# Will this change to a Trainium2 kernel pass its check?

The kernel runs 3 model parts in a row (gemma, jetmoe, whisper) on the 8 cores of one Trainium2 chip. It is written with Tile and Bass and kept as a source tree under src/, which a build step joins into one file. The check builds it, runs it in the instruction-level simulator with the race detector on, and compares the outputs with a reference. The source before the change passes.

## The change

~~~diff
--- a/src/common/plan.py
+++ b/src/common/plan.py
@@ -31,8 +31,10 @@
 }
 DENSE = {"w": (110592, 24576), "hid": (143232, 11264), "x": (188416, 19712)}
 WHISPER = {
-    "remote": (0, 32768),
-    "first": (32768, 57344),
+    "remote": (24576, 32768),
+    "first": (57344, 16384),
+    "second": (0, 24576),
+    "third": (73728, 16384),
     "memT": (90112, 15360),
     "late": (106496, 28672),
     "early": (135168, 8064),
@@ -46,7 +48,7 @@
     "gain": (2, 3), "y": (2, 3), "row_y": 1, "row_x": 1, "sum_y": 0, "sum_x": 6, "x1T": 0, "r2": 6,
     "w_gate": (4, 2), "w_up": (5, 3),
     "w_gate_piped": (0, 2, 4), "w_up_piped": (1, 3, 5),
-    "y2": (6, 5), "row_z": (0, 0, 0, 1), "sum_z": (7, 2, 7, 0),
+    "part": (6, 1, 5), "y2": (2, 2, 2, 7), "row_z": 0, "sum_z": (7, 7, 7, 0),
 }
 DOWN_BANKS = ((0, 3), (3, 3), (6, 3), (9, 3), (12, 2), (14, 2))
 CUT_BANKS = ({"vector": 0, "scalar": 1}, {"vector": 2, "scalar": 3}, {"vector": 4}, {"scalar": 5})
@@ -64,10 +66,11 @@
 }
 KV_BANKS = [2, 3, 4]
 KV_BANKS_BESIDE_SCORES = [6, 7]
-check_apart([JETMOE[r] for r in ("ws", "early", "late")], [GEMMA[r] for r in ("hid0", "h2", "wo")])
-check_apart([WHISPER[r] for r in ("first", "memT", "early")], [JETMOE[r] for r in ("recv", "ws", "keep")])
+FIRST = ("first", "second", "third")
+check_apart([JETMOE[r] for r in ("ws", "early", "late")], [GEMMA[r] for r in ("hid0", "h2", "hid3", "wo")])
+check_apart([WHISPER[r] for r in (*FIRST, "memT", "early")], [JETMOE[r] for r in ("recv", "ws", "keep")])
 check_apart([JETMOE[r] for r in ("mine0", "mine2")], [*DENSE.values(), *(WHISPER[r] for r in WHISPER)])
-check_apart([WHISPER[r] for r in ("remote", "first", "memT", "early")], DENSE.values())
+check_apart([WHISPER[r] for r in ("remote", *FIRST, "memT", "early")], DENSE.values())
 check_apart([JETMOE["x"], JETMOE["next"]], [*DENSE.values(), *(WHISPER[r] for r in WHISPER if r != "x")])
 assert GEMMA_Y == JETMOE["x"] and JETMOE["next"] == WHISPER["x"]
 
--- a/src/gemma/config.py
+++ b/src/gemma/config.py
@@ -8,6 +8,7 @@
 FF = 9216
 FC = FF // N_CORES
 NG = 3
+NF = 9
 EPS = 1e-6
 ROOT_D = 1.0 / 48.0
 CAP = 50.0
@@ -15,7 +16,8 @@
 BIG = 3.0e38
 def input_shard_spec():
     return {
-        **cut("w_q w_k w_v w_o w_gate w_up w_down", None, EIGHT),
+        **cut("w_q w_k w_v w_o w_gate w_up", None, EIGHT),
+        **cut("w_down", EIGHT, None),
         **cut("g_a2 g_m g_m2", EIGHT),
     }
 
--- a/src/gemma/loads.py
+++ b/src/gemma/loads.py
@@ -1,7 +1,7 @@
 import concourse.bass as bass
 from src.common.base import N_CORES, P
 from src.common.stream import in_steps, row, runs, tiles_of, whole
-from src.gemma.config import COLS, KD, NT
+from src.gemma.config import COLS, D, KD, NT
 from src.gemma.plan import gate_up_columns
 def rest(k, which):
     w, pieces = k.w_rest[which], []
@@ -43,13 +43,11 @@
         loads.append(main_rows(k, name, w, slice(384 * g, 384 * (g + 1)), 8))
     k.stream.load(f"ld_gu{g}", loads, after=after)
 def load_down(k, places):
-    rows = k.ins["w_down"].rearrange("(n i p) c -> n p i c", p=P, i=2)
-    loads = []
+    rows, loads = tiles_of(k.ins["w_down"]), []
     for region, count in places:
         for _ in range(count):
-            n = len(k.w_down) // 2
-            w = k.tile(region, f"w_down{n}", [P, 2, COLS])
-            k.w_down += [w[:, 0, :], w[:, 1, :]]
-            loads.append(whole(w, rows[n]))
+            n = len(k.w_down)
+            k.w_down.append(k.tile(region, f"w_down{n}", [P, D]))
+            loads.append(whole(k.w_down[n], rows[:, n, :]))
     k.stream.load(f"ld_down{len(k.w_down)}", loads)
 
--- a/src/gemma/mlp.py
+++ b/src/gemma/mlp.py
@@ -1,6 +1,7 @@
 from src.common.base import ACTF, ALU, N_CORES, P, SP, ts
-from src.common.matmul import accumulate, accumulate_in_parts
-from src.gemma.config import COLS, D, KD, NG
+from src.common.evacuate import copy
+from src.common.matmul import accumulate
+from src.gemma.config import COLS, D, KD, NF
 from src.gemma.norm import add_residual, scale, weigh
 def operands(k, name, g, t, j):
     f = P * (3 * g + j)
@@ -19,12 +20,11 @@
     nc.vector.tensor_tensor(out=gate[:], in0=ps["w_gate"][:], in1=r2, op=ALU.mult)
     nc.scalar.activation(out=gelu[:], in_=gate[:], func=ACTF.Gelu_apprx_tanh)
     nc.vector.tensor_tensor(out=up[:], in0=ps["w_up"][:], in1=r2, op=ALU.mult)
-    h = k.hid_mine[n % len(k.hid_mine)]
-    nc.vector.tensor_tensor(out=h[:], in0=gelu[:], in1=up[:], op=ALU.mult)
+    nc.vector.tensor_tensor(out=k.hid[t, g][:], in0=gelu[:], in1=up[:], op=ALU.mult)
 def gate_up_pipeline(k, g, t, n):
     nc, names = k.nc, ("w_gate", "w_up")
     ps = {name: k.bank(name + "_piped", [P, 3, P], turn=n) for name in names}
-    gate, gelu, up, h = k.gate, k.gelu[n % 2], k.up[n % 2], k.hid_mine[n % len(k.hid_mine)]
+    gate, gelu, up, h = k.gate, k.gelu[n % 2], k.up[n % 2], k.hid[t, g]
     pe, dve, act = range(3)
     read = [*(k.w_all[name, g] for name in names), *k.w_rest.values(), k.h_main[t], k.h_rest[t]]
     r2 = k.r2[:, t : t + 1, :].to_broadcast([P, 3, P])
@@ -44,16 +44,22 @@
         s.wait(nc.vector, activated, s.mark(scaled_up, dve, [ps["w_up"], k.r2]))
         hidden = nc.vector.tensor_tensor(out=h[:], in0=gelu[:], in1=up[:], op=ALU.mult)
         s.mark(hidden, dve, [gelu, up, h])
-def send_hidden(k, g, t, n):
-    k.ex_hid.gather(k.hid[t, g][:], k.hid_mine[n % len(k.hid_mine)][:])
-ORDER = [(g, r, j) for g in range(NG) for r in range(N_CORES) for j in range(3)]
-LAST_GROUP = (NG - 1) * N_CORES * 3
-SHARE_BEHIND, FINISH_BEHIND = 8, 60
-CUTS = ((LAST_GROUP,), (LAST_GROUP, LAST_GROUP + SHARE_BEHIND), (SHARE_BEHIND,), (SHARE_BEHIND, FINISH_BEHIND))
+FINISH_BEHIND, SUM_BEHIND, SHARE_BEHIND = 3, 5, 6
 def down(k, t):
+    part = k.y_part[t % 2]
+    for owner in range(N_CORES):
+        if owner in (FINISH_BEHIND, SUM_BEHIND, SHARE_BEHIND):
+            yield
+        ps = k.bank("part", [P, COLS], turn=N_CORES * t + owner)
+        cols = ts(owner, COLS)
+        last = accumulate(k.nc, ps[:], [(k.hid[t, n // 3][:, n % 3, :], k.w_down[n][:, cols]) for n in range(NF)])
+        if t == 0 and owner == 0:
+            k.hidden_used = last
+        copy(k.nc, ("vector", "scalar")[owner % 2], part[:, owner, :], ps[:])
+    k.ex_out.scatter(k.y_parts[t][:], part[:], "R p S c -> S p R c")
+def total(k, t):
     y = k.bank("y2", [P, COLS], turn=t)
-    pairs = [(k.hid[t, g][:, r, j, :], k.w_down[9 * r + 3 * g + j]) for g, r, j in ORDER]
-    yield from accumulate_in_parts(k.nc, y[:], pairs, CUTS[t])
+    accumulate(k.nc, y[:], [(k.const.ident[:], k.y_parts[t][:, r, :]) for r in range(N_CORES)])
     weigh(k, t, "z", y[:], k.g_m2[:], k.zg[t][:])
 def finish(k, t):
     add_residual(k, t, "z", k.y_mine[t][:], k.zg[t][:], k.x1[:, t, :])
@@ -61,7 +67,7 @@
 def send_residual(k, t):
     k.ex_out.gather(k.y_all[t][:], k.x1[:, t, :])
 def send_unscaled(k, t):
-    k.ex_out.gather(k.zg_all[:], k.zg[t][:])
+    k.ex_last.gather(k.zg_all[:], k.zg[t][:])
 def finish_here(k, t, first):
     y, zg = (tile[:].rearrange("p r c -> p (r c)") for tile in (k.y_all[t], k.zg_all))
     r = scale(k, t, "z")
--- a/src/gemma/order.py
+++ b/src/gemma/order.py
@@ -10,7 +10,7 @@
 from src.gemma.config import COLS, D, KD, NG, NT
 from src.gemma.loads import load_attention, load_columns, load_down, load_first_group, load_gate_up
 from src.gemma.mlp import (
-    down, finish, finish_here, gate_up, gate_up_pipeline, send_hidden, send_residual, send_unscaled, store,
+    down, finish, finish_here, gate_up, gate_up_pipeline, send_residual, send_unscaled, store, total,
 )
 from src.gemma.norm import make_gain, make_row_gain, share
 from src.gemma.oproj import mlp_input, mlp_scale, output_projection, residual
@@ -99,8 +99,8 @@
     residual(k, 2)
     share(k, 1, "x")
 def first_group(k):
-    k.free("hid0", "hid1", "hid2", "hid3")
-    k.hid = {(t, g): k.tile(f"hid{t}", f"hid{t}{g}", [P, N_CORES, 3, P]) for t in range(NT) for g in range(NG)}
+    k.free("hid3")
+    k.hid = {(t, g): k.tile("hid3", f"hid{t}{g}", [P, 3, P]) for t in range(NT) for g in range(NG)}
     s = [mlp_scale(k, t) for t in range(NT)]
     u = [gate_up(k, 0, t, t) for t in range(NT)]
     run(u[0], 1)
@@ -113,66 +113,62 @@
     mlp_input(k, 3)
     play((u[1], 1), s[0], u[0], (u[1], 1), (s[1], 1), (u[1], 1), s[1], u[1], (u[2], 3), (s[2], 1))
     k.ex.settle()
-    k.ex_hid = Exchange(k.net, [tile[:] for tile in k.hid.values()], sends=12, lanes=5, stream="hid")
     load_gate_up(k, 2, None)
     k.free("wo")
-    load_down(k, [("wo", 8)])
-    send_hidden(k, 0, 0, 0)
-    send_hidden(k, 0, 1, 1)
-    play((u[3], 1), s[2], u[2])
-    send_hidden(k, 0, 2, 2)
-    play((u[3], 1), (s[3], 1), (u[3], 1), s[3], u[3])
-    send_hidden(k, 0, 3, 3)
+    load_down(k, [("wo", 2)])
+    play((u[3], 1), s[2], u[2], (u[3], 1), (s[3], 1), (u[3], 1), s[3], u[3])
     k.free("w0")
-    load_down(k, [("w0", 21)])
+    load_down(k, [("w0", 5), ("hid3", 2)])
 def other_groups(k):
     for n in range(NT, NG * NT):
         g, t = divmod(n, NT)
-        if n >= len(k.hid_mine):
-            k.ex_hid.release(k.hid_mine[n % len(k.hid_mine)])
         gate_up_pipeline(k, g, t, n)
-        send_hidden(k, g, t, n)
         if n == 7:
-            k.free("w1")
-            load_down(k, [("w1", 7)])
             yield
 def output(k, first):
-    k.free("w2", "wr")
+    k.free("h2", "hid0", "w1", "w2", "wr")
     k.y_mine = [k.tile("w2", f"y_mine{t}", [P, COLS]) for t in range(NT - 1)]
     k.row["z"] = k.tile("w2", "row_z", [P, P], F32)
     k.y_all = [k.tile("w2", f"y{t}", [P, N_CORES, COLS], at=GEMMA_Y[0] - GEMMA["w2"][0] + t * 2 * D) for t in range(NT)]
-    k.zg = [k.tile("wr", f"zg{t}", [P, COLS], F32) for t in range(NT - 1)] + [k.tile("wr", "zg3", [P, COLS])]
-    k.zg_all = k.tile("wr", "zg_all", [P, N_CORES, COLS])
-    k.rows["z"] = k.tile("wr", "rows_z", [P, P], F32)
-    k.ex_out = Exchange(k.net, [tile[:] for tile in (*k.y_all, k.rows["z"], k.zg_all)], sends=9, lanes=9, stream="out")
+    places = (("w1", None), ("wr", None), ("hid0", None), ("h2", 8192))
+    k.y_parts = [k.tile(r, f"y_parts{t}", [P, N_CORES, COLS], at=at) for t, (r, at) in enumerate(places)]
+    k.y_part = [k.tile(r, f"y_part{n}", [P, N_CORES, COLS], at=at) for n, (r, at) in enumerate((("h2", 12800), ("wr", None)))]
+    k.zg = [k.tile("w1", f"zg{t}", [P, COLS], F32) for t in range(NT - 1)] + [k.tile("h2", "zg3", [P, COLS], at=17408)]
+    k.rows["z"] = k.tile("hid0", "rows_z", [P, P], F32)
+    written = [tile[:] for tile in (*k.y_parts, *k.y_all, k.rows["z"])]
+    k.ex_out = Exchange(k.net, written, sends=12, lanes=9, stream="out")
     products = [down(k, t) for t in range(NT)]
-    k.hidden_sent = next(products[0])
-    run(products[1], 1)
+    run(products[0])
     yield
-    run(products[0])
     for t in (1, 2, 3):
+        run(products[t], 1)
+        if t > 1:
+            finish(k, t - 2)
+        run(products[t], 1)
+        total(k, t - 1)
         run(products[t], 1)
         share(k, t - 1, "z")
         if t == 1:
-            k.ex_hid.settle()
             k.ex.settle()
         if t == 2:
             send_residual(k, 3)
         if t == 3:
-            finish(k, 0)
-            finish(k, 1)
             k.ex_out.release(k.x1)
+            k.free("wr")
+            k.zg_all = k.tile("wr", "zg_all", [P, N_CORES, COLS])
+            k.ex_last = Exchange(k.net, [k.zg_all[:]], sends=1, lanes=1, stream="last")
         yield
-        if t == 3:
-            run(products[t], 1)
-            finish(k, 2)
         run(products[t])
     yield
+    finish(k, 2)
+    yield
+    total(k, 3)
     share(k, 3, "z")
     send_unscaled(k, 3)
     yield
     yield from finish_here(k, 3, first)
     k.ex_out.settle()
+    k.ex_last.settle()
 def handed(k):
     return Handed([tile[:].rearrange("p r c -> p (r c)") for tile in k.y_all])
 
--- a/src/gemma/plan.py
+++ b/src/gemma/plan.py
@@ -19,7 +19,6 @@
     lay("keep", F32, sx=[P, NT], sx_eps=[P, NT], ra=[P, NT], r2=[P, NT, P], diag=[P, P], gate=[P, 3, P])
     lay("keep", F32, st=(2, [P, 8]), shares=(NT, [P, 8]), r=(NT, [P, 8]))
     lay("keep", x1T=(NT, [P, 2, P]), x1rT=(NT, [16, 2, P]), gelu=(2, [P, 3, P]), up=(2, [P, 3, P]))
-    lay("keep", hid_mine=(5, [P, 3, P]))
     k.row = {n: k.tile("keep", f"row_{n}", [P, P], F32) for n in "yx"}
     k.rows = {n: k.tile("keep", f"rows_{n}", [P, P], F32) for n in "yx"}
     k.w_rest = {name: k.tile("wr", f"{name}_rest", [P, 2, FC]) for name in ("w_gate", "w_up")}
--- a/src/jetmoe/config.py
+++ b/src/jetmoe/config.py
@@ -34,8 +34,8 @@
     + [(16, 3, 12, 4), (19, 2, 12, 4), (21, 1, 12, 4)]
 )
 SPENT_FROM = len(DOWN) - RING
-RING_PARTS = (0, 2, 6, RING, 2 * N_PIECES + len(DOWN))
-BESIDE = dict(dmas=4, flight=6)
+RING_AT = (3, 4, 5, 6, 7, 8, 0, 1, 2, 9, 10)
+RING_PARTS = (0, 6, 7, RING, 2 * N_PIECES + len(DOWN))
 COMPLETE = (9, 11, 14, 14)
 SEND_BEHIND = COMPLETE[1]
 FSJ = FSL // 16
--- a/src/jetmoe/loads.py
+++ b/src/jetmoe/loads.py
@@ -1,16 +1,16 @@
 import concourse.bass as bass
 from src.common.base import P, ts
 from src.common.stream import in_steps, runs, tiles_of, whole
-from src.jetmoe.config import BESIDE, DOWN, E, FSJ, N_PIECES, ND, OWN, PIECE, RING, RING_PARTS, TB
+from src.jetmoe.config import DOWN, E, FSJ, N_PIECES, ND, OWN, PIECE, RING_PARTS, TB
 def load_shared(k):
     slices = [in_steps(k.ws[:, n], runs(k.ins[name], ND), 4)[1] for n, name in enumerate(("w_sg", "w_su"))]
-    k.stream.load("shared", [([k.ws], slices[0] + slices[1])], flight=BESIDE["flight"])
+    k.stream.load("shared", [([k.ws], slices[0] + slices[1])])
 def load_shared_down(k):
     k.stream.load("shared_down", [whole(k.wsd, runs(k.ins["w_sd"], FSJ))])
 def load_routed(k, part, after=None):
     pieces = weight_pieces(k.ins)
     lo, hi = RING_PARTS[part], RING_PARTS[part + 1]
-    k.stream.load(f"routed{part}", [(k.ring, pieces[lo:hi])], after=after, **(BESIDE if hi < RING else {}))
+    k.stream.load(f"routed{part}", [(k.ring, pieces[lo:hi])], after=after)
 def load_small(k):
     nc, ins = k.nc, k.ins
     k.space.lay(k, "early", gT16=[P, ND], gates_own=[OWN, E])
--- a/src/jetmoe/order.py
+++ b/src/jetmoe/order.py
@@ -29,9 +29,10 @@
     place_tiles(k)
     load_small(k)
     load_shared(k)
+    load_routed(k, 0)
     make_constants(k)
 def prefetch(k, after):
-    load_routed(k, 0, after)
+    load_routed(k, 1, after)
     k.nc.scalar.preload_act_table(ACTF.Silu)
     make_zeros(k, "late")
 def receive(k, handed):
@@ -59,13 +60,14 @@
     between()
     transpose_half(k, b, 1, "scalar")
     gather_tile(k, b)
-def last_tiles(k):
+def third_tile(k):
     sum_squares(k, 0)
     gather_tile(k, 2)
     transpose_half(k, 2, 0, "vector")
     transpose_half(k, 2, 1, "scalar")
     sum_squares(k, 1)
     norm_scales(k, 0)
+def last_tile(k):
     gather_tile(k, 3)
     for b in (2, 3):
         sum_squares(k, b)
--- a/src/jetmoe/plan.py
+++ b/src/jetmoe/plan.py
@@ -3,7 +3,7 @@
 from src.common.sections import Signals
 from src.common.stream import Ring
 from src.jetmoe.config import (
-    batch_width, BATCHES, CAP, D, DSL, E, FSJ, FSL, N_BANKS, N_GROUPS, ND, NEXT_D, NF, OWN, PIECE, RING, STRIDE, T,
+    batch_width, BATCHES, CAP, D, DSL, E, FSJ, FSL, N_BANKS, N_GROUPS, ND, NEXT_D, NF, OWN, PIECE, RING_AT, STRIDE, T,
     TB,
 )
 MINE1 = 16384
@@ -24,7 +24,7 @@
     lay("keep", hs=(2, [P, FSL]), s_send=[P, TB, DSL], wsd=[P, FSJ, DSL])
     k.junk = k.tile("keep", "junk", [P, D], at=KEEP_JUNK)
     lay("early", gates=[P, TB, E])
-    k.ring = Ring(k.tc, [k.tile("ring", f"ring{i}", [P, PIECE]) for i in range(RING)])
+    k.ring = Ring(k.tc, [k.tile("ring", f"ring{i}", [P, PIECE], at=2 * PIECE * at) for i, at in enumerate(RING_AT)])
     lay("hs_all", hs_all=[P, FSJ, T])
     lay("next", x_next=[P, NEXT_D])
     k.y_recv = [k.tile("recv", f"y_recv{i}", [P, 2, batch_width(i)]) for i in batches]
--- a/src/schedule.py
+++ b/src/schedule.py
@@ -23,20 +23,20 @@
     run(mlp)
     jetmoe.route(j, 0)
     run(tail, 1)
-    jetmoe.prefetch(j, after=g.hidden_sent)
+    jetmoe.prefetch(j, after=g.hidden_used)
     jetmoe.receive(j, gemma.handed(g))
     for t in range(3):
         run(tail, 1)
-        if t == 0:
-            jetmoe.load_routed(j, 1)
-        else:
+        if t > 0:
             jetmoe.route(j, t)
     run(tail, 1)
     jetmoe.tile_ahead(j, 0, between=lambda: run(tail, 1))
     jetmoe.tile_ahead(j, 1)
     run(tail, 1)
+    jetmoe.third_tile(j)
+    run(tail, 1)
     jetmoe.load_routed(j, 2, after=g.last_sum)
-    jetmoe.last_tiles(j)
+    jetmoe.last_tile(j)
     run(tail)
     jetmoe.connect(j)
     for t in range(4):
--- a/src/whisper/loads.py
+++ b/src/whisper/loads.py
@@ -3,7 +3,8 @@
 from src.whisper.config import CW, D, IN_FLIGHT, LAST, LATE_IN_FLIGHT, NC, NF, NK, NM, UP
 def vectors(k):
     k.space.lay(k, "first", rowsA=[2, D], b_qkv=[1, 3, CW], b_ck=[1, 320])
-    k.space.lay(k, "first", rowsB=[4, D], rowsO=[3, CW], b_cv=[1, 320], b_cq=[1, CW], b_up=[1, UP])
+    k.space.lay(k, "first", rowsO=[3, CW], b_cv=[1, 320], b_cq=[1, CW], b_up=[1, UP])
+    k.space.lay(k, "second", rowsB=[4, D])
     def rows(tile, names):
         return [tile], [(tile[n : n + 1], row(k.ins[s][:])) for n, s in enumerate(names.split())]
     qkv = [k.b_qkv], [(k.b_qkv[:, n], row(k.ins["b_" + s][:])) for n, s in enumerate("qkv")]
@@ -15,10 +16,10 @@
     heads, own = (2, [P, 5, 320]), [P, NK, CW]
     first, rest = vectors(k)
     k.mem = [k.tile("first", "mem0", [P, D])]
-    k.space.lay(k, "first", w_ck=heads, w_qkv=(3, own))
-    k.mem += [k.tile("first", f"mem{f}", [P, D]) for f in range(1, NF)]
-    k.space.lay(k, "first", w_cv=heads, w_cq=own)
-    k.space.lay(k, "first", w_oO=[P, NC, CW], w_oC=[P, 2, CW])
+    k.space.lay(k, "first", w_ck=heads)
+    k.space.lay(k, "second", w_qkv=(3, own), w_oO=[P, NC, CW], w_oC=[P, 2, CW])
+    k.mem += [k.tile("second" if f < 4 else "third", f"mem{f}", [P, D]) for f in range(1, NF)]
+    k.space.lay(k, "third", w_cv=heads, w_cq=own)
     memr = tiles_of(ins["mem"])
     wck, wcv = runs(ins["w_ck"], NK), runs(ins["w_cv"], NK)
     wo = ins["w_o"][:, :].rearrange("(i r) c -> r i c", r=320)
--- a/src/whisper/order.py
+++ b/src/whisper/order.py
@@ -38,7 +38,7 @@
     rows_sent = yield
     load_frames(k, rows_sent)
     k.nc.scalar.preload_act_table_set("natural_log_exp_and_others")
-    make_zeros(k, "first")
+    make_zeros(k, "second")
     keep_warm(k, 9, 7)
     core_registers(k)
     constants(k)
--- a/src/whisper/vectors.py
+++ b/src/whisper/vectors.py
@@ -13,7 +13,7 @@
     nc.vector.memset(k.second[:, 1:2], 1.0)
     k.eps = k.tile("first", "eps", [P, 1], F32)
     nc.vector.memset(k.eps[:], EPS)
-    k.space.lay(k, "first", QA=[P, 120], QB=[P, 120], QC=[P, 120])
+    k.space.lay(k, "third", QA=[P, 120], QB=[P, 120], QC=[P, 120])
     for t in (k.QA, k.QB, k.QC):
         nc.vector.memset(t[:], 0.0)
 def more_constants(k):
@@ -29,7 +29,8 @@
     k.mark["cleared"] = k.nc.gpsimd.memset(k.OUT[:], 0.0)
 def row_tables(k):
     pool = k.nc.gpsimd
-    k.space.lay(k, "first", sel=[120, 2, 128], tok=[120, 2, T], tokC=[120, TC])
+    k.space.lay(k, "third", sel=[120, 2, 128], tok=[120, 2, T])
+    k.tokC = k.tile("first", "tokC", [120, TC])
     pool.memset(k.sel[:], 1.0)
     pool.memset(k.tok[:], 0.0)
     pool.memset(k.tokC[:], 0.0)
~~~

## Review

The diff moves regions of WHISPER, replaces the hidden exchange of gemma with partial sums and relocates tiles. The question for this file: what offsets and sizes do the GEMMA, JETMOE and WHISPER regions have, and which banks are assigned?

~~~text
$ cat -n src/common/plan.py | sed -n '1,80p'
1	from src.common.arena import check_apart
2	CONST = (210688, 2304)
3	GEMMA = {
4	    "h2": (0, 18432),
5	    "hid0": (18432, 18432),
6	    "hid1": (36864, 18432),
7	    "hid2": (55296, 18432),
8	    "hid3": (73728, 18432),
9	    "wo": (92160, 9216),
10	    "wr": (101376, 9216),
11	    "w0": (110592, 24576),
12	    "w1": (135168, 24576),
13	    "w2": (159744, 24576),
14	    "keep": (184320, 26368),
15	}
16	GEMMA_Y = (162176, 18432)
17	JETMOE = {
18	    "ring": (0, 90112),
19	    "hs_all": (90112, 11264),
20	    "mine2": (105472, 1024),
21	    "mine0": (159744, 1536),
22	    "xT": (110592, 16384),
23	    "recv": (126976, 8192),
24	    "rows": (135168, 8064),
25	    "ws": (143232, 11264),
26	    "early": (154496, 5248),
27	    "x": (162176, 18432),
28	    "late": (180608, 3712),
29	    "keep": (184320, 23808),
30	    "next": (208128, 2560),
31	}
32	DENSE = {"w": (110592, 24576), "hid": (143232, 11264), "x": (188416, 19712)}
33	WHISPER = {
34	    "remote": (0, 32768),
35	    "first": (32768, 57344),
36	    "memT": (90112, 15360),
37	    "late": (106496, 28672),
38	    "early": (135168, 8064),
39	    "wide": (143232, 15744),
40	    "work": (180608, 27520),
41	    "x": (208128, 2560),
42	}
43	GEMMA_BANKS = {
44	    "xT": (0, 1, 6), "rot": 7, "k": 2, "v": 3, "q": (4, 5),
45	    "scores": 6, "turned": 1, "mix": 7,
46	    "gain": (2, 3), "y": (2, 3), "row_y": 1, "row_x": 1, "sum_y": 0, "sum_x": 6, "x1T": 0, "r2": 6,
47	    "w_gate": (4, 2), "w_up": (5, 3),
48	    "w_gate_piped": (0, 2, 4), "w_up_piped": (1, 3, 5),
49	    "y2": (6, 5), "row_z": (0, 0, 0, 1), "sum_z": (7, 2, 7, 0),
50	}
51	DOWN_BANKS = ((0, 3), (3, 3), (6, 3), (9, 3), (12, 2), (14, 2))
52	CUT_BANKS = ({"vector": 0, "scalar": 1}, {"vector": 2, "scalar": 3}, {"vector": 4}, {"scalar": 5})
53	TURN_BANKS = ((6, 7), (6, 7), (0, 1), (4, 5))
54	SUM_BANKS = ({"vector": 2, "scalar": 3}, {"vector": 6, "scalar": 7}, {"vector": 6}, {"scalar": 7})
55	WHISPER_BANKS = {
56	    "b_qkv": 2, "columns": 5,
57	    "x_own": 3, "hT": (7, 5), "qk": 6, "v": 7, "qk_turned": 5, "qkc_turned": 7,
58	    "self_scores": (6, 5, 7), "self_P": 6, "self_mix": 5,
59	    "project": (5, 6), "gram": 7,
60	    "memT": (0, 1),
61	    "cq_rows": 0, "cq_gb": 5, "cq": 7, "cq_turned": 7, "cqc": 5,
62	    "scores": (0, 3), "P": (0, 1, 3, 4), "norm": 0, "mix": 2, "mix_c": 5,
63	    "up_gb": 4, "x2_turned": 7, "up": (0, 1, 2, 3, 4), "ln3": 6, "down": (7, 5, 0), "reduce": 4,
64	}
65	KV_BANKS = [2, 3, 4]
66	KV_BANKS_BESIDE_SCORES = [6, 7]
67	check_apart([JETMOE[r] for r in ("ws", "early", "late")], [GEMMA[r] for r in ("hid0", "h2", "wo")])
68	check_apart([WHISPER[r] for r in ("first", "memT", "early")], [JETMOE[r] for r in ("recv", "ws", "keep")])
69	check_apart([JETMOE[r] for r in ("mine0", "mine2")], [*DENSE.values(), *(WHISPER[r] for r in WHISPER)])
70	check_apart([WHISPER[r] for r in ("remote", "first", "memT", "early")], DENSE.values())
71	check_apart([JETMOE["x"], JETMOE["next"]], [*DENSE.values(), *(WHISPER[r] for r in WHISPER if r != "x")])
72	assert GEMMA_Y == JETMOE["x"] and JETMOE["next"] == WHISPER["x"]
~~~

The plan gives GEMMA hid3 at 73728 for 18432 bytes, h2 at 0, hid0 at 18432, and JETMOE ring over 0 to 90112, so ring pieces share bytes with the new partial tiles. Hazards to follow: early ring loads against live gemma tiles, reused hid3, exchange counts, banks 6, 1, 5, 2, 7, and zg_all placed in wr. Question: in which order do these steps run in the schedule?

~~~text
$ cat -n src/schedule.py | sed -n '1,80p'
1	from src.common.steps import run
2	from src.gemma import order as gemma
3	from src.jetmoe import order as jetmoe
4	from src.whisper import order as whisper
5	def run_layers(program):
6	    with program.tc.manual_schedule():
7	        g, j, w = gemma.Gemma(program), jetmoe.Jetmoe(program), whisper.Whisper(program)
8	        gemma.attention(g)
9	        gemma.first_group(g)
10	        gemma_to_jetmoe(g, j)
11	        jetmoe.before_routed(j)
12	        jetmoe.routed(j)
13	        jetmoe_to_whisper(j, w)
14	        whisper.self_attention(w)
15	        whisper.self_output(w)
16	        whisper.cross_attention(w)
17	        whisper.cross_mixing(w)
18	        whisper.cross_output(w, stores=lambda: jetmoe.collected(j))
19	def gemma_to_jetmoe(g, j):
20	    mlp, tail = gemma.other_groups(g), gemma.output(g, first=jetmoe.D)
21	    run(mlp, 1)
22	    jetmoe.begin(j)
23	    run(mlp)
24	    jetmoe.route(j, 0)
25	    run(tail, 1)
26	    jetmoe.prefetch(j, after=g.hidden_sent)
27	    jetmoe.receive(j, gemma.handed(g))
28	    for t in range(3):
29	        run(tail, 1)
30	        if t == 0:
31	            jetmoe.load_routed(j, 1)
32	        else:
33	            jetmoe.route(j, t)
34	    run(tail, 1)
35	    jetmoe.tile_ahead(j, 0, between=lambda: run(tail, 1))
36	    jetmoe.tile_ahead(j, 1)
37	    run(tail, 1)
38	    jetmoe.load_routed(j, 2, after=g.last_sum)
39	    jetmoe.last_tiles(j)
40	    run(tail)
41	    jetmoe.connect(j)
42	    for t in range(4):
43	        gemma.store(g, t)
44	    jetmoe.load_shared_down(j)
45	    jetmoe.load_routed(j, 3)
46	def jetmoe_to_whisper(j, w):
47	    head, tail = whisper.prepare(w), jetmoe.combine(j)
48	    run(head, 1)
49	    run(tail, 1)
50	    head.send(j.rows_sent)
51	    run(tail)
52	    run(head)
53	    jetmoe.fallback(j)
54	    whisper.connect(w, jetmoe.handed(j))
55	    jetmoe.open_root(j)
56	    w.drips += jetmoe.collections(j)
~~~

Question for this file: in which order do the gemma phases up to attention run and create exchanges?

~~~text
$ cat -n src/gemma/order.py | sed -n '1,80p'
1	from src.common.arena import Space
2	from src.common.base import F32, N_CORES, P
3	from src.common.exchange import Exchange
4	from src.common.handover import Handed
5	from src.common.matmul import keep_warm, make_zeros
6	from src.common.plan import GEMMA, GEMMA_BANKS, GEMMA_Y
7	from src.common.program import Layer
8	from src.common.steps import play, run
9	from src.gemma.attention import attend, make_mask
10	from src.gemma.config import COLS, D, KD, NG, NT
11	from src.gemma.loads import load_attention, load_columns, load_down, load_first_group, load_gate_up
12	from src.gemma.mlp import (
13	    down, finish, finish_here, gate_up, gate_up_pipeline, send_hidden, send_residual, send_unscaled, store,
14	)
15	from src.gemma.norm import make_gain, make_row_gain, share
16	from src.gemma.oproj import mlp_input, mlp_scale, output_projection, residual
17	from src.gemma.plan import place_tiles
18	from src.gemma.qkv import (
19	    input_scale, input_stats, load_tables, project_k, project_q, project_v, rotary_tables, rotate_k, transpose_x,
20	)
21	class Gemma(Layer):
22	    def __init__(self, program):
23	        super().__init__(program, "gemma", Space(program.arena, "gemma", GEMMA, GEMMA_BANKS))
24	        self.w_all, self.w_main, self.w_down = {}, {}, []
25	def prologue(k):
26	    place_tiles(k)
27	    early = [*k.k_raw, *k.v, *k.mixT, *k.rows.values(), *k.h_main, *k.h_rest]
28	    k.ex = Exchange(k.net, [tile[:] for tile in early], sends=24, lanes=6, stream="early")
29	    load_attention(k)
30	    load_first_group(k, "w_gate", None)
31	    k.const.make_ones()
32	    load_tables(k)
33	    load_columns(k)
34	    make_zeros(k, "w2")
35	    keep_warm(k, 9, 7)
36	    k.const.make_identity()
37	    make_mask(k)
38	    k.program.rank("gpsimd")
39	    k.ga = make_gain(k, "ga", k.ga_raw[:], [P, KD])
40	    k.const.make_identity32()
41	    transpose_x(k, 0, range(3), "vector")
42	    input_stats(k, 0)
43	    keep_warm(k, 4, 4)
44	    transpose_x(k, 1, (0, 1), "vector")
45	    transpose_x(k, 1, (2,), "scalar")
46	    input_stats(k, 1)
47	    input_scale(k, 0)
48	    project_k(k, 0)
49	    rot = [rotary_tables(k, u) for u in range(2)]
50	    run(rot[0], 1)
51	    keep_warm(k, 7, 4)
52	    project_v(k, 0)
53	    transpose_x(k, 2, (0, 1), "vector")
54	    transpose_x(k, 2, (2,), "scalar")
55	    run(rot[0])
56	    transpose_x(k, 3, (0, 1), "vector")
57	    transpose_x(k, 3, (2,), "scalar")
58	    input_stats(k, 2)
59	    input_stats(k, 3)
60	    rotate_k(k, 0)
61	    project_k(k, 1)
62	    input_scale(k, 1)
63	    project_v(k, 1)
64	    run(rot[1], 1)
65	    return rot[1]
66	def attention(k):
67	    attention_output(k, attend_tiles(k, prologue(k)))
68	def attend_tiles(k, rot1):
69	    q, a = ([stage(k, t) for t in range(NT)] for stage in (project_q, attend))
70	    play(q[0], rot1, (q[1], 1), (a[0], 1), q[1], (a[0], 1), (q[2], 1), (a[1], 1), a[0])
71	    rotate_k(k, 1)
72	    play(q[2], (a[1], 1), (q[3], 2), a[1], (a[2], 1), q[3], lambda: keep_warm(k, 4, 4), (a[2], 1), (a[3], 1), a[2])
73	    k.g_a2, k.g_m2 = make_row_gain(k, "g_a2", 0), make_row_gain(k, "g_m2", 1)
74	    k.gm = make_gain(k, "gm", k.gm_raw[:], [P, 2])
75	    k.gr = make_gain(k, "gr", k.gr_raw[:], [16, 2])
76	    keep_warm(k, 4, 4)
77	    return a[3]
78	def attention_output(k, last):
79	    o = [output_projection(k, t) for t in range(NT)]
80	    play((last, 1), (o[0], 1), last, o[0], (o[1], 1))
~~~

Question: how does Exchange use written tiles, sends and lanes?

~~~text
$ cat -n src/common/exchange.py | sed -n '1,80p'
1	import concourse.bass as bass
2	from concourse.kernels.custom_comms import collective
3	from src.common.base import ALL, ALU
4	from src.common.peers import Peers
5	RING = 51
6	EVERY_ENGINE = 16
7	class Net:
8	    def __init__(self, tc):
9	        self.tc, self.nc, self.peers, self.opened = tc, tc.nc, Peers(tc), 0
10	    def block(self, buffers, slots, stream):
11	        n = slots if self.opened else RING
12	        self.opened += 1
13	        return self.tc.collective(replica_groups=ALL, shared_outs=list(buffers), sems=n, stream=stream)
14	class Exchange:
15	    def __init__(self, net, buffers, sends, lanes, stream=None, tally=False):
16	        self.tc, self.nc, self.peers = net.tc, net.nc, net.peers
17	        self.block = net.block(buffers, sends + lanes, stream)
18	        self.cc = self.block.__enter__()
19	        slots = list(self.cc.sems)[-(sends + lanes) :]
20	        self.arrivals, self.lanes, self.tally = slots[:sends], slots[sends:], tally
21	        self.unread = []
22	        self.to_root = []
23	        self.at_root = []
24	    def _lane(self, wanted=True):
25	        if not wanted:
26	            return None
27	        lane = self.lanes.pop(0)
28	        self.lanes.append(lane)
29	        while not self.tally and any(u[0] is lane for u in self.unread):
30	            self._settle_oldest()
31	        return lane
32	    def _close(self):
33	        if self.block is not None:
34	            self.block.__exit__(None, None, None)
35	            self.block = None
36	    def _sent(self, lane, count, sources):
37	        self._close()
38	        if lane is not None:
39	            self.unread.append((lane, count, sources))
40	    @property
41	    def last_send(self):
42	        return self.cc.last_trigger
43	    def everyone(self, dst, src, announce=True, lane=True, **pattern):
44	        arrived, lane = self.arrivals.pop(0), self._lane(lane)
45	        how = {} if lane is None else {"local_sem": lane}
46	        inc = self.cc.remote_dma_broadcast_einops(dst, src, remote_sem=arrived, **how, **pattern)
47	        self._sent(lane, self.nc.gpsimd.remote_dma_broadcast_local_sem_inc, [src])
48	        if announce:
49	            self.announce((arrived, inc, [dst]))
50	        return arrived, inc, [dst]
51	    def scatter(self, dst, src, pattern, **how):
52	        return self.everyone(dst, src, rearrange=pattern, **how)
53	    def gather(self, dst, src):
54	        free = " ".join("abcd"[: len(src.shape) - 1])
55	        return self.everyone(dst, src, repeat=f"R p {free} -> S p R {free}")
56	    def announce(self, arrival):
57	        sem, inc, buffers = arrival
58	        self.cc.wait_inc(sem, inc, acquire=buffers)
59	    def _transfer(self, to, mask, pieces, arrived):
60	        pieces = [([src], [bass.Dst(dst, rid=to.rid, pnc=to.pnc, write_sem=arrived.sem)]) for dst, src in pieces]
61	        return bass.RemoteDMATransfer(dma_engine_mask=mask, pieces=pieces, alu_op=bass.HOSTGEN_ALU_COPY)
62	    def pair(self, moves):
63	        arrived, lane = self.arrivals.pop(0), self._lane()
64	        share = EVERY_ENGINE // len(moves(0))
65	        for arm, rank in self.peers.arms():
66	            transfers = []
67	            for n, (flip, pieces) in enumerate(moves(rank % 2)):
68	                to, mask = self.peers.reach(arm, rank ^ flip)
69	                mine = sum(1 << e for e in range(n * share, (n + 1) * share))
70	                assert mask & mine == mine, (arm.logical, mask)
71	                transfers.append(self._transfer(to, mine, pieces, arrived))
72	            self.cc.remote_dma_fused(transfers, local_sem=lane)
73	        every = [piece for parity in range(2) for _, pieces in moves(parity) for piece in pieces]
74	        self._sent(lane, EVERY_ENGINE, [src for _, src in every])
75	        self.announce((arrived, EVERY_ENGINE, [dst for dst, _ in every]))
76	    def root(self, pieces, buffers, lane=True, own=False, wait=True):
77	        arrived, lane = self.arrivals.pop(0), self._lane(lane)
78	        if lane is not None:
79	            self.to_root.append((lane, [src for _, src in pieces(0)]))
80	        for arm, rank in self.peers.arms():
~~~

Question for norm.py: which banks and tiles do share, scale, weigh and add_residual use?

~~~text
$ cat -n src/gemma/norm.py | sed -n '1,80p'
1	from src.common.base import ALU, F32, P
2	from src.common.matmul import spread_row
3	from src.common.norms import rsqrt_of_shares, share_column, square_sum
4	from src.gemma.config import COLS, EPS, ROOT_D
5	def make_gain(k, name, raw, shape):
6	    gain = k.tile("keep", name, shape, F32)
7	    k.nc.vector.tensor_scalar_add(gain[:], raw, 1.0)
8	    return gain
9	def make_row_gain(k, name, i):
10	    ps = k.bank("gain", [P, COLS], turn=i)
11	    spread_row(k.nc, ps[:], k.g2_raw[:, i, :], k.const)
12	    return make_gain(k, name, ps[:], [P, COLS])
13	def own_squares(k, values, total):
14	    square_sum(k.nc, k.junk[:, 0 : values.shape[1]], values, total, scale=ROOT_D)
15	def share(k, t, n):
16	    i, exchange = "yxz".index(n), k.ex_out if n == "z" else k.ex
17	    rows = k.rows[n][32 * t : 32 * t + 8, :]
18	    row = k.row[n][32 * t : 32 * t + 1, :]
19	    k.last_row = share_column(k, exchange, k.shares[t][:, i : i + 1], row, rows, f"row_{n}", turn=t)
20	def scale(k, t, n):
21	    eight, i = slice(32 * t, 32 * t + 8), "yxz".index(n)
22	    r = k.r[t][:, 2 * i : 2 * i + 2]
23	    return rsqrt_of_shares(k, k.rows[n][eight, :], k.const.ones32[eight, 0:1], r, EPS, f"sum_{n}", turn=t)
24	def weigh(k, t, n, y, gain, out):
25	    i = "yxz".index(n)
26	    own_squares(k, y, k.shares[t][:, i : i + 1])
27	    k.nc.vector.tensor_tensor(out=out, in0=y, in1=gain, op=ALU.mult)
28	def add_residual(k, t, n, out, y, x):
29	    k.nc.vector.scalar_tensor_tensor(out=out, in0=y, scalar=scale(k, t, n), in1=x, op0=ALU.mult, op1=ALU.add)
~~~

ex_out keeps unread sources until a lane comes round, or release or settle. New hazard: down(2) and down(3) overwrite y_part[0] and y_part[1], still sources of earlier scatters, with no release of them in the diff. Question: what exactly do release, settle and _settle_oldest wait for?

~~~text
$ cat -n src/common/exchange.py | sed -n '76,150p'
76	    def root(self, pieces, buffers, lane=True, own=False, wait=True):
77	        arrived, lane = self.arrivals.pop(0), self._lane(lane)
78	        if lane is not None:
79	            self.to_root.append((lane, [src for _, src in pieces(0)]))
80	        for arm, rank in self.peers.arms():
81	            to, mask = self.peers.reach(arm, 0)
82	            if rank or own:
83	                how = {} if lane is None else {"local_sem": lane}
84	                self.cc.remote_dma_fused([self._transfer(to, mask, pieces(rank), arrived)], **how)
85	            if not rank and wait:
86	                self._wait_at_root(arrived, own, mask, buffers)
87	        self._close()
88	        if not wait:
89	            self.at_root.append((arrived, own))
90	    def _wait_at_root(self, arrived, own, mask, buffers):
91	        increments = self.peers.root_increments + own * mask.bit_count()
92	        self.cc.wait_inc(arrived, increments, acquire=list(buffers))
93	    def root_arrived(self, buffers):
94	        for arm, rank in self.peers.arms():
95	            mask = self.peers.reach(arm, 0)[1]
96	            sent = [s for s, (_, own) in zip(self.to_root, self.at_root) if rank or own]
97	            for lane in {id(lane): lane for lane, _ in sent}.values():
98	                sources = [sources for other, sources in sent if other is lane]
99	                count = len(sources) * mask.bit_count()
100	                self.cc.wait_inc(lane, count, acquire_for_writing=sum(sources, []), block_collective=True)
101	            for arrived, own in () if rank else self.at_root:
102	                self._wait_at_root(arrived, own, mask, buffers)
103	        self.at_root, self.to_root = [], []
104	    def _settle_oldest(self):
105	        lane, count, sources = self.unread.pop(0)
106	        self.cc.wait_inc(lane, count, acquire_for_writing=sources, block_collective=True)
107	    def release(self, tile):
108	        while any(src.tensor.name == tile[:].tensor.name for u in self.unread for src in u[2]):
109	            self._settle_oldest()
110	    def settle(self):
111	        if self.tally and self.unread:
112	            sources = [src for u in self.unread for src in u[2]]
113	            self.unread = [(self.unread[0][0], sum(u[1] for u in self.unread), sources)]
114	        while self.unread:
115	            self._settle_oldest()
116	def sum_over_cores(tc, part, total):
117	    collective(tc, "AllReduce", ALU.add, ALL, ins=[part], outs=[total])
118	def gather_over_cores(tc, part, every):
119	    collective(tc, "AllGather", ALU.bypass, ALL, ins=[part], outs=[every])
~~~

Release and settle issue the GpSimd wait on the lane. Question: where does the library describe acquire_for_writing for the source tiles of a send?

~~~text
$ grep -rnE 'acquire_for_writing|may still read|source of (a|the) send' lib/concourse/tile.py
(library or docs, not printed)
~~~

Question: who must order a write of a source behind a send with local_sem?

~~~text
$ cat -n lib/concourse/tile.py | sed -n '596,675p'
(library or docs, not printed)
~~~

Norm.py showed that share for z sends through ex_out by share_column. Question for norms.py: how many sends does one share issue, and what does it read?

~~~text
$ cat -n src/common/norms.py | sed -n '1,50p'
1	from src.common.base import ACTF, ALU, AX, P
2	from src.common.evacuate import copy
3	from src.common.matmul import accumulate
4	def square_sum(nc, junk, values, total, scale=1.0):
5	    return nc.scalar.activation(out=junk, in_=values, func=ACTF.Square, scale=scale, accum_out=total)
6	def rsqrt_by_power(nc, out, x, const):
7	    exponent = const.minus_half[0 : x.shape[0]]
8	    if x.shape[1] > 1:
9	        exponent = exponent.to_broadcast(list(x.shape))
10	    return nc.gpsimd.tensor_tensor(out=out, in0=x, in1=exponent, op=ALU.pow)
11	def rsqrt_by_root(nc, out, root, x, scale, eps):
12	    nc.scalar.activation(root, x, ACTF.Sqrt, scale=scale, bias=eps)
13	    return nc.vector.reciprocal(out, root)
14	def rsqrt_by_log(nc, out, x, eps=None):
15	    bias = {} if eps is None else {"bias": eps}
16	    nc.scalar.activation(out=out, in_=x, func=ACTF.Ln, scale=1.0, **bias)
17	    return nc.scalar.activation(out=out, in_=out, func=ACTF.Exp, scale=-0.5)
18	def row_moments(nc, out, partial, x, width=512):
19	    parts = range(0, x.shape[1], width)
20	    for n, lo in enumerate(parts):
21	        nc.vector.bn_stats(out=partial[:, n, :], in_=x[:, lo : min(lo + width, x.shape[1])])
22	    return nc.vector.bn_aggr(out=out, in_=partial)
23	def share_column(k, exchange, column, row, rows, bank, turn=0):
24	    ps = k.bank(bank, [1, P], turn=turn)
25	    k.nc.tensor.matmul(ps[:], column, k.const.ident32[:], start=True, stop=True)
26	    last = copy(k.nc, "scalar", row, ps[:])
27	    exchange.everyone(rows, row, repeat="R p q -> S (R p) q")
28	    return last
29	def rsqrt_of_shares(k, rows, ones, scratch, eps, bank, turn=0):
30	    ps = k.bank(bank, [P, 1], turn=turn)
31	    k.last_sum = k.nc.tensor.matmul(ps[:], rows, ones, start=True, stop=True)
32	    k.nc.vector.tensor_scalar_add(scratch[:, 0:1], ps[:], eps)
33	    rsqrt_by_power(k.nc, scratch[:, 1:2], scratch[:, 0:1], k.const)
34	    return scratch[:, 1:2]
35	def share_moments(k, exchange, halves, width, st, junk, shares, bank):
36	    nc, tokens = k.nc, halves[0].shape[1]
37	    gram = k.bank(bank, [tokens, tokens + 1])
38	    for n, half in enumerate(halves):
39	        how = dict(stop=n == len(halves) - 1, skip_group_check=True)
40	        nc.tensor.matmul(gram[:, 0:tokens], lhsT=half, rhs=half, start=n == 0, **how)
41	        ones = k.const.ones[0 : half.shape[0], 0:1]
42	        nc.tensor.matmul(gram[:, tokens : tokens + 1], lhsT=half, rhs=ones, start=False, **how)
43	    nc.vector.scalar_tensor_tensor(
44	        out=junk, in0=gram[:, 0:tokens], scalar=1.0 / width, in1=k.const.ident32[:tokens, :tokens], op0=ALU.mult,
45	        op1=ALU.mult, accum_out=st[:, 1:2],
46	    )
47	    total = gram[:, tokens : tokens + 1]
48	    nc.vector.tensor_scalar(out=st[:, 0:1], in0=total, scalar1=-1.0 / width, scalar2=None, op0=ALU.mult)
49	    exchange.gather(shares, st)
50	def shared_moments(nc, tile, shares):
~~~

Lines 632 to 645 of tile.py leave the end of the source read of a send with local_sem to the kernel. Share sends one more source, and the first release in output stands at t == 3. Question: do route, receive or prefetch in jetmoe put any cross-core wait between scatter 0 and down(2)?

~~~text
$ cat -n src/jetmoe/order.py | sed -n '20,85p'
20	)
21	from src.jetmoe.plan import place_tiles
22	from src.jetmoe.route import make_constants, pick_mine, route_counts, route_positions, routing_products
23	from src.jetmoe.routed import gate_section, up_section, up_start_section
24	from src.jetmoe.shared import shared_activate, shared_gather_send, shared_products, shared_rows_exchange, shared_turn
25	class Jetmoe(Layer):
26	    def __init__(self, program):
27	        super().__init__(program, "jetmoe", Space(program.arena, "jetmoe", JETMOE, {}))
28	def begin(k):
29	    place_tiles(k)
30	    load_small(k)
31	    load_shared(k)
32	    make_constants(k)
33	def prefetch(k, after):
34	    load_routed(k, 0, after)
35	    k.nc.scalar.preload_act_table(ACTF.Silu)
36	    make_zeros(k, "late")
37	def receive(k, handed):
38	    k.x = handed.columns(D)
39	def route(k, step):
40	    if step == 0:
41	        route_counts(k)
42	        owned_mask(k)
43	        owner_totals(k)
44	        overflow_limits(k)
45	    elif step == 1:
46	        routing_products(k)
47	        route_positions(k)
48	        window_starts(k)
49	        overflow_counts(k)
50	        owned_positions(k)
51	        pick_mine(k)
52	        weigh_rows(k)
53	    else:
54	        overflow_flag(k)
55	        weigh_turn(k)
56	        load_slots_in_use(k)
57	def tile_ahead(k, b, between=lambda: None):
58	    transpose_half(k, b, 0, "vector")
59	    between()
60	    transpose_half(k, b, 1, "scalar")
61	    gather_tile(k, b)
62	def last_tiles(k):
63	    sum_squares(k, 0)
64	    gather_tile(k, 2)
65	    transpose_half(k, 2, 0, "vector")
66	    transpose_half(k, 2, 1, "scalar")
67	    sum_squares(k, 1)
68	    norm_scales(k, 0)
69	    gather_tile(k, 3)
70	    for b in (2, 3):
71	        sum_squares(k, b)
72	    for h in range(2):
73	        transpose_half(k, 3, h, "vector")
74	    norm_scales(k, 1)
75	def connect(k):
76	    remote = [k.hs_all[:], k.sx[0:OWN, :], k.x_next[:], *(tile[:] for tile in k.y_recv)]
77	    k.ex = Exchange(k.net, remote, sends=3 + len(BATCHES) + 2, lanes=len(BATCHES) + 1)
78	def before_routed(k):
79	    shared_products(k, 0)
80	    hs = [shared_activate(k, 0)]
81	    shared_products(k, 1)
82	    slot_scales_prepare(k)
83	    slot_scales(k)
84	    hs.append(shared_activate(k, 1))
85	    evacuate_gathered(k, (ND - 1,))
~~~

jetmoe.route showed no exchange in its lines. The moved WHISPER regions stay unchecked. Question: which values of D, CW, NC, NF, NK, T, TC and UP in this file fix the sizes of the new first, second and third?

~~~text
$ cat -n src/whisper/config.py | sed -n '1,50p'
1	from src.common.base import cut, EIGHT, PAIRS
2	T = 96
3	D = 1280
4	NK = 10
5	NC = 8
6	CW = 160
7	HF = 768
8	NF = 6
9	UP = 640
10	NM = 5
11	EPS = 1e-5
12	SCALE = 0.125
13	NA, NB, TC = 60, 36, 48
14	IN_FLIGHT = 4
15	LATE_IN_FLIGHT = 5
16	LAST = 3
17	def input_shard_spec():
18	    return {
19	        **cut("mem", "hbm", None),
20	        **cut("w_q w_k w_v w_o w_cq w_co w_up", None, EIGHT),
21	        **cut("b_q b_k b_v b_o b_cq b_co b_up b_down", EIGHT),
22	        **cut("w_ck w_cv", None, PAIRS),
23	        **cut("b_ck b_cv", PAIRS),
24	        **cut("w_down", EIGHT, None),
25	    }
~~~

Question: which remote sends and waits exist in src/jetmoe, which could order the cores before down(2)?

~~~text
$ grep -rnE 'ex\.|Exchange|wait_inc|sum_over|gather_over|settle' src/jetmoe
src/jetmoe/fallback.py:7:from src.common.exchange import gather_over_cores, sum_over_cores
src/jetmoe/fallback.py:50:    gather_over_cores(k.tc, own[:, :], every[:, :])
src/jetmoe/fallback.py:112:    sum_over_cores(tc, part[:, :], total[:, :])
src/jetmoe/shared.py:47:        sent.append(k.ex.everyone(k.hs_all[:, js, :], src, announce=False, lane=False, **how))
src/jetmoe/shared.py:66:    return k.ex.scatter(sx, k.s_send[:], "R (S i) b f -> S (i b) R f", announce=False, lane=False)
src/jetmoe/order.py:3:from src.common.exchange import Exchange
src/jetmoe/order.py:77:    k.ex = Exchange(k.net, remote, sends=3 + len(BATCHES) + 2, lanes=len(BATCHES) + 1)
src/jetmoe/order.py:102:        k.ex.announce(arrival)
src/jetmoe/order.py:108:    k.rows_sent = k.ex.last_send
src/jetmoe/order.py:111:    k.ex.announce(shared)
src/jetmoe/order.py:115:        k.ex.announce(rows[i])
src/jetmoe/order.py:120:    k.ex.settle()
src/jetmoe/order.py:126:    k.ex_root = Exchange(k.net, [k.y[:]], sends=len(BATCHES) * TB, lanes=len(BATCHES), stream="root")
src/jetmoe/combine.py:9:    return k.ex.scatter(k.y_recv[i][:], k.y_send[i][:], pattern, announce=False, lane=i > 0)
~~~

The jetmoe grep showed its first Exchange in connect, order.py line 77, which schedule.py calls only after output is run out, so route adds no exchange between scatter 0 and down(2). What does the check report for the two reused y_part tiles?

## Verdict

1. The change replaces the hidden gathers by partial products. down(t) copies eight blocks into y_part[t % 2] and ex_out.scatter sends it, so down(2) and down(3) overwrite sources of scatters 0 and 1.
2. Before, hid_mine was guarded by ex_hid.release, a line the diff removes.
3. Each ex_out send in output takes a local_sem lane, and ex_out waits on it only at the lane's reuse, release or settle (exchange.py 24-31, 104-115). Tile does not track such a send's end (tile.py 632-641). Before down(2) ex_out sends scatter 0, share 0, scatter 1, on three of nine lanes: no reuse. k.ex.settle concerns other sends. ex_out.release(x1) comes after down(3)'s copies of owners 0 to 5.
4. A peer's answer, the row of share 0, is read in finish(0), after down(2) has copied owners 0 to 2. total(0) awaits arrivals on this core, not this core's reads for others. jetmoe opens its Exchange later (order.py 77). Nothing read orders the overwrite: data race.
5. Memory: hid3 holds 12*768 + 2*4608 = 18432 bytes and fits. WHISPER third: 5120+6400+3200+768+512+384 = 16384, fits; second 24064 of 24576. zg_all overlays y_parts1 after total(1), and y_part1 lies beyond it.
6. Open: early ring loads against live gemma tiles, the after edge of part 2, banks 6, 1, 5, 2 and 7, and whisper's remote against the ring. These weigh less than step 4.

Forecast: data race.

## The check

~~~text
tile_stack_gemma_jetmoe_whisper.py: 50 modules, 3115 lines
E   concourse.bass_interp.WorkerRaceCondition: Worker process crashed during simulation: 1 (exit code 1), 2 (exit code 1), 3 (exit code 1), 4 (exit code 1), 5 (exit code 1), 6 (exit code 1), 7 (exit code 1), 8 (exit code 1)
E   Worker 1 raised bass_rust.RaceCondition: Single-core race (core 0)
E   WRITE(gemma_y_part0_3429) without proper synchronization with prior op READ(gemma_y_part0_3429) that updates collective_12_88 to 16, but this WRITE only waited on collective_12_88 >= 0. The prior op reads the source of core 0's remote-DMA group 26: 1 of 8 directions arrived; core 0 semaphore 101: arrival value 16, this WRITE is ordered after 16 (semaphore values counted in increments since the start of the program).
E   Prior Instruction I-3527 :  PL RemoteDMABroadcastHostgenTriggerAnt wait:S[monotonic_254]>=R[Pool_monotonic_254_cnt] out=[dt.bfloat16@gemma_y_parts0_3425_set:[[2304, 128], [1, 2304]]] in=[dt.bfloat16@gemma_y_part0_3429_set:[[2304, 128], [1, 2304]]] contiguous_bytes=576 remote_sem=101 remote_sem_name=collective_0_88 local_sem_update=SyncUpdate(sync_type='semaphore', id=113, ant_name='collective_12_88', update_mode='sem-add-imm', update_value=16, update_reg=None) src_stride_d=576 src_stride_i=262144 src_stride_j=0 dst_stride_s=576 dst_stride_i=262144 dst_stride_j=0 dim_i=128 dim_j=1 dst_shared=False cce=0 cce_dtype=0 replica_group_size=8 port_peer_only=False  layer=timed_kernel
E   Current Instruction I-3653 : DVE TensorCopy wait:S[PE_88]>=1110 out=[dt.bfloat16@gemma_y_part0_3429_set:[[2304, 128], [1, 288]]] in=[dt.float32@gemma_part_123_3643_set:[[288, 128], [1, 288]]]  update:S[DVE_88]++1 layer=timed_kernel
E   Prior READ AP: PhysicalAccessPattern(ap=[[2304, 128], [1, 288]], offset=0, dtype=dt.bfloat16, dynamic_ap_info=None, memref='gemma_y_part0_3429', memsetref='gemma_y_part0_3429_set', shape_register=None, bass_ap=None)
E   Current WRITE AP: PhysicalAccessPattern(ap=[[2304, 128], [1, 288]], offset=0, dtype=dt.bfloat16, dynamic_ap_info=None, memref='gemma_y_part0_3429', memsetref='gemma_y_part0_3429_set', shape_register=None, bass_ap=None)
E   Shadow view of prior READ:1381
E   Shadow view of current WRITE:1381
E   Prior Instruction Traceback:
E     File "test_sim_stack_gemma_jetmoe_whisper.py", line 1161, in test_tile_stack_gemma_jetmoe_whisper
E       _rtest()
E     File "test_sim_stack_gemma_jetmoe_whisper.py", line 867, in test_tile_stack_gemma_jetmoe_whisper
E       _ret = tile_stack_gemma_jetmoe_whisper_kernel(tc, ins, outs)
E     File "src/main.py:11, in tile_stack_gemma_jetmoe_whisper_kernel
E       schedule__run_layers(common_program__Program(tc, ins, outs, list(SPECS), sbuf, psum))
E     File "src/schedule.py:10, in schedule__run_layers
E       schedule__gemma_to_jetmoe(g, j)
E     File "src/schedule.py:25, in schedule__gemma_to_jetmoe
E       common_steps__run(tail, 1)
E     File "src/common/steps.py:4, in common_steps__run
E       next(steps)
E     File "src/gemma/order.py:141, in gemma_order__output
E       common_steps__run(products[0])
E     File "src/common/steps.py:4, in common_steps__run
E       next(steps)
E     File "src/gemma/mlp.py:59, in gemma_mlp__down
E       k.ex_out.scatter(k.y_parts[t][:], part[:], "R p S c -> S p R c")
E     File "src/common/exchange.py:52, in scatter
E       return self.everyone(dst, src, rearrange=pattern, **how)
E     File "src/common/exchange.py:46, in everyone
E       inc = self.cc.remote_dma_broadcast_einops(dst, src, remote_sem=arrived, **how, **pattern)
E     File "concourse/tile.py", line 989, in remote_dma_broadcast_einops
E     File "concourse/bass.py", line 830, in remote_dma_broadcast_einops
E   Current Instruction Traceback:
E     File "test_sim_stack_gemma_jetmoe_whisper.py", line 1161, in test_tile_stack_gemma_jetmoe_whisper
E       _rtest()
E     File "test_sim_stack_gemma_jetmoe_whisper.py", line 867, in test_tile_stack_gemma_jetmoe_whisper
...
E     File "src/common/evacuate.py:4, in common_evacuate__copy
E       return nc.vector.tensor_copy(out, src)
E   caused by RuntimeError: in instruction I-3653: OpDebugInfo(OpDebugInfoData { op_name: None, tensorizer_id: None, filename: Some("tile_stack_gemma_jetmoe_whisper.py"), lineno: Some(584), bass_funcname: Some("common_evacuate__copy"), kernel_name: Some("test_tile_stack_gemma_jetmoe_whisper:timed_kernel"), 
E   (The other workers' errors are in this exception's `raised`, and on stderr.)
1 failed
~~~

## Finding the cause

The check reported a race: the DVE copy at evacuate.py line 4 writes gemma_y_part0 while the scatter of down, mlp.py line 59, may still read it. The diff adds no release of that tile. Does a release ahead of the copies in down order both reused sources?

The message names gemma_y_part0: I-3527, the broadcast of mlp.py line 59 run for products[0] (order.py line 141), reads it, and its local semaphore collective_12_88 reaches 16 when the read is over. I-3653, a DVE TensorCopy into columns 0 to 287, waits on PE only and on that semaphore at 0. The block written is owner 0 of a later down, and down(2) is the first that takes y_part[0] again. The change added part = k.y_part[t % 2] with two tiles for four scatters and no release. With a local_sem slot Tile keeps no track of when the send is done (tile.py 632-641), and ex_out waits for that only when a lane is reused, or in release or settle; none of these precedes down(2). down(3) likely repeats it on y_part[1].

~~~diff
--- a/src/gemma/mlp.py
+++ b/src/gemma/mlp.py
@@ -47,6 +47,7 @@
 FINISH_BEHIND, SUM_BEHIND, SHARE_BEHIND = 3, 5, 6
 def down(k, t):
     part = k.y_part[t % 2]
+    k.ex_out.release(part)
     for owner in range(N_CORES):
         if owner in (FINISH_BEHIND, SUM_BEHIND, SHARE_BEHIND):
             yield
~~~

The race on gemma_y_part0 should be gone, since the GpSimd wait on the lane holds the copies of down(2) behind the read of scatter 0, and those of down(3) behind scatter 1. The kernel likely passes; the hazards left open could still show.

~~~text
tile_stack_gemma_jetmoe_whisper.py: 50 modules, 3116 lines
Relative error of output 0 in the simulator: 7.949e-03
Relative error of output 1 in the simulator: 8.996e-03
Relative error of output 2 in the simulator: 1.013e-02
1 passed
~~~

## Why

In src/gemma/mlp.py the changed down(t) fills k.y_part[t % 2] and ex_out.scatter sends it, so two tiles serve four scatters. The failing run reported a RaceCondition: a DVE TensorCopy wrote gemma_y_part0 without being ordered behind the earlier scatter's read of it; that scatter adds 16 to collective_12_88, and the copy had waited only for a value of 0. With k.ex_out.release(part) ahead of the copies, and nothing else altered, the check passed. The runs do not isolate gemma_y_part1: the quoted error names gemma_y_part0, and the added line covers both tiles. In these runs, rewriting a sent y_part tile with no wait for its send failed, while a release ahead of the rewrite held, as ex_hid.release did for hid_mine before the change.

Read before the verdict: src/common/plan.py:1-80, src/schedule.py:1-80, src/gemma/order.py:1-80, src/common/exchange.py:1-80, src/gemma/norm.py:1-80, src/common/exchange.py:76-150, lib/concourse/tile.py:596-675, src/common/norms.py:1-50, src/jetmoe/order.py:20-85, src/whisper/config.py:1-50.
